# Will this change to a Trainium2 kernel pass its check?

The kernel runs 3 model parts in a row (cnx2, whispe, mpt1b) on the 8 cores of one Trainium2 chip. It is written with Tile and Bass and kept as a source tree under src/, which a build step joins into one file. The check builds it, runs it in the instruction-level simulator with the race detector on, and compares the outputs with a reference. The source before the change passes.

## The change

~~~diff
--- a/src/common/exchange.py
+++ b/src/common/exchange.py
@@ -18,22 +18,12 @@
 class Exchange:
     def __init__(self, k):
         self.k, self.used = k, 0
-        self.block = k.tc.collective(replica_groups=GROUPS, shared_outs=[k.t(b)[:] for b in BUFFERS + deliver.BUFFERS], sems=RING + 28)
+        self.block = k.tc.collective(replica_groups=GROUPS, shared_outs=[k.t(b)[:] for b in BUFFERS + deliver.BUFFERS], sems=RING)
     def __enter__(self):
         self.cc = self.block.__enter__()
         return self
     def __exit__(self, *e):
         return self.block.__exit__(*e)
-    def probe(self, ap, n):
-        sems = self.cc.sems[RING + 7 * n : RING + 7 * n + 7]
-        for arm in self.k.tc.SwitchCoreId([deliver.POOL], n=128):
-            r = arm.logical % 8
-            if r:
-                pid, rid, mask = deliver.route(arm)
-                self.cc.remote_sem_update(sems[r - 1], pid=pid, routing_id=rid, dma_engine_mask=mask & -mask, release_for_reading=[ap] if ap is not None else [])
-            else:
-                for s in sems:
-                    self.cc.wait_inc(s, 1, block_collective=True)
     def slot(self):
         self.used += 1
         return self.cc.sems[self.used % RING]
--- a/src/common/stream.py
+++ b/src/common/stream.py
@@ -6,7 +6,7 @@
     def __init__(self, k):
         self.k, self.turn = k, 0
         self.ring = [k.tc.alloc_semaphore(f"stream_{i}") for i in range(RING)]
-    def window(self, name, entries, after=None):
+    def window(self, name, entries, after=None, trickle=False):
         done = {}
         with self.k.tc.tile_critical(name=f"stream_{name}", done=done) as section:
             if after is not None:
@@ -14,8 +14,10 @@
             for copies in entries:
                 sem = self.ring[self.turn % RING]
                 self.turn += 1
-                for _, out, src in copies:
+                for i, (_, out, src) in enumerate(copies):
                     self.k.sp.dma_start(out, src).then_inc(sem, PER_COPY)
+                    if trickle:
+                        self.k.sp.wait_ge(sem, PER_COPY * (i + 1))
                 tiles = list({id(t): t for t, _, _ in copies}.values())
                 done[(sem, PER_COPY * len(copies))] = tiles
 
--- a/src/mpt1b/plan.py
+++ b/src/mpt1b/plan.py
@@ -8,11 +8,11 @@
     p.add("m_wtmp", [P, 2, 3, COLS], F32, "crit", "norm3")
     p.add("m_top", [P, G], F32, "crit", "norm3")
     p.add("m_wo", [P, 2 * G, COLS], BF, "oproj", "oproj3")
-    turned = (("start", "norm0", "norm0"), ("up", "grn", "grn"), ("up", "turn", "turn"), ("down", "turn", "oproj"))
+    turned = (("start", "norm0", "norm0"), ("up", "grn", "grn"), ("qkv", "crit", "crit"), ("oproj", "crit", "crit"))
     for i, (loaded, begin, end) in enumerate(turned):
         p.add(f"m_k{i}", [P, CHUNKS // 4, RUN, E], BF, loaded, end)
         p.add(f"m_kT{i}", [E, PAIRS // 4, PAST], BF, begin, "scores")
-        p.add(f"m_v{i}", [P, CHUNKS // 4, RUN, E], BF, "norm2" if i < 1 else "ffn", "mix")
+        p.add(f"m_v{i}", [P, CHUNKS // 4, RUN, E], BF, "tail" if i < 1 else "ffn", "mix")
     p.add("m_slope", [PAIRS, 1], BF, "start", "norm1")
     p.add("m_nslope", [PAIRS, 1], F32, "start", "norm1")
     p.add("m_alibi", [PAIRS, PAST + 1], F32, "start", "scores")
@@ -39,6 +39,9 @@
     w = k.t("m_wraw")
     half = lambda n, s: k.ins[f"mpt1b_w_{n}"][s * 1024 : s * 1024 + 1024, :].rearrange("(p g) f -> p g f", p=P)
     return [[(w, w[:, i, s, :, :], half(n, s)) for i, n in enumerate("qkv") for s in range(2)]]
+def value_pieces(k, quarter):
+    t, src = k.t(f"m_v{quarter}"), past(k, "v")[quarter]
+    return [[(t, t[:, c, :, :], src[:, c, :, :]) for c in range(CHUNKS // 4)]]
 def value_loads(k, quarters):
     return [whole(k, f"m_v{i}", past(k, "v")[i]) for i in quarters]
 def project_loads(k):
--- a/src/mpt1b/qkv.py
+++ b/src/mpt1b/qkv.py
@@ -16,12 +16,13 @@
     for i in range(3):
         for hd in range(HPC):
             for g in range(G):
-                k.pe.matmul(ps[:, i * HPC + hd, :], k.t("m_w")[:, g, i, hd * E : hd * E + E], n3[:, :, 8 * g : 8 * g + 8], start=g == 0, stop=g == G - 1)
+                m = k.pe.matmul(ps[:, i * HPC + hd, :], k.t("m_w")[:, g, i, hd * E : hd * E + E], n3[:, :, 8 * g : 8 * g + 8], start=g == 0, stop=g == G - 1)
     q, kk, v = (ps[:, i * HPC : i * HPC + HPC, :] for i in range(3))
     k.act.mul(k.t("m_qT")[:], q, SCALE)
     k.dve.tensor_scalar(k.t("m_qs")[:], q, SCALE, None, MUL)
     k.dve.tensor_tensor(k.t("m_qk")[:].rearrange("p b h -> p h b"), k.t("m_qs")[:], kk, MUL)
     k.act.copy(k.t("m_vT")[:].rearrange("p b h -> p h b"), v)
+    return m
 def residual(k, y):
     own = y[:, :, bass.ds(k.pid_dve % 4 * 16, 16)].rearrange("p r (g j) -> p r g j", j=8)
     k.dve.tensor_copy(k.t("m_y1")[:].rearrange("p g (r j) -> p r g j", j=8), own)
--- a/src/schedule.py
+++ b/src/schedule.py
@@ -47,7 +47,6 @@
         step("dve" if i % 2 else "act")
 def front(k, x):
     k.act.dma_start(k.t("c_taps")[:], cplan.taps(k))
-    x.probe(None, 0)
     k.pid = k.sp.partition_id()
     k.stream.window("front", cplan.front_loads(k) + cplan.up_loads(k) + mplan.key_loads(k, (0,)))
     consts.make(k)
@@ -62,13 +61,10 @@
     conv.selection(k)
     conv.turn(k)
     next(diagonals, None)
-    x.probe(k.t("c_xT")[:], 1)
     consts.make_rest(k)
     halves = conv.convolve(k)
     n = rows.normalize(k, "c_n", halves, slice(0, 96), 1e-6)
-    x.probe(k.t("c_n_n")[:96, :], 2)
     rows.turn(k, n, slice(0, 96), (4, 5), [(k.t("c_h"), slice(0, 96))], runs=True)
-    x.probe(k.t("c_h")[:], 3)
     gather_groups(k, x, pieces(k.t("rx_a"), 2, 96), k.t("c_h"))
     c_ga, c_ba, c_bup, _ = columns.parts(k, "cv", cplan.WIDTHS)
     gains.bias(k, k.t("c_bup")[:], k.t("c_wup"), c_ba, c_bup, 6)
@@ -78,7 +74,7 @@
 def first_layer(k, x, keys):
     alternate(keys[:8])
     def window(after):
-        loads = cplan.down_loads(k) + mplan.key_loads(k, (1, 2))
+        loads = cplan.down_loads(k) + mplan.key_loads(k, (1,))
         k.stream.window("up", loads, after)
     def between():
         finish.bias_rows(k)
@@ -96,7 +92,7 @@
         for i in range(4):
             first = down.down(k, part, half, i, i, i)
             if half == i == 0:
-                k.stream.window("down", wplan.attention_loads(k) + mplan.key_loads(k, (3,)), first)
+                k.stream.window("down", wplan.attention_loads(k), first)
         x.scatter_rows(recv[:, half, :, :].rearrange("p i c -> p (i c)"), part[:, half, :, :].rearrange("p i c -> p (i c)"))
     return finish.begin(k, slice(64, 128), (6, 7))
 def second_layer(k, x, y0, keys):
@@ -104,11 +100,12 @@
     partt, recvt = k.t("c_partt"), k.t("rx_c")[:, :2048].rearrange("p (h i c) -> p h i c", h=2, i=2)
     for half in range(2):
         for i in range(2):
-            down.down(k, partt, half, i, 4 + i, 2 * half + i)
+            last = down.down(k, partt, half, i, 4 + i, 2 * half + i)
     consts.cast(k)
     kcache.alibi(k)
     kcache.mask(k)
     k.pid_dve = k.dve.partition_id()
+    k.stream.window("tail", mplan.value_pieces(k, 0), last, trickle=True)
     qkv.bias(k, b_a, k.t("wm")[:, 32:35], 4)
     for step in gains.scale(k, k.t("w_wqkv")[:].rearrange("p n g e -> p g n e"), g_a):
         step()
@@ -123,9 +120,9 @@
         k.act.copy(k.t("c_y0")[OWN, 512 * half : 512 * half + 512], ps)
     x.scatter_rows(recvt.rearrange("p h i c -> p (h i c)"), partt[:].rearrange("p h i c -> p (h i c)"))
     x.gather_rows(k.t("rx_y0")[:], k.t("c_y0")[64:80, :])
-    alternate(keys[16:28])
+    consts.warm(k, 6, 5)
     last = qkv.project(k, h1T)
-    k.stream.window("attn", wplan.project_loads(k) + wplan.forward_loads(k), last)
+    k.stream.window("attn", wplan.project_loads(k) + wplan.forward_loads(k) + mplan.key_loads(k, (2,)), last)
     qkv.finish(k)
     qkv.turn_v(k, 5)
     attn.attend(k)
@@ -134,47 +131,46 @@
     consts.table(k, GELU)
     gains.bias(k, k.t("w_bup")[:], k.t("w_wup"), b_m, b_up, 7)
     x2 = oproj.begin(k, (0, 1))
+    for step in gains.scale(k, k.t("w_wup"), g_m):
+        step()
+    consts.warm(k, 8, 7)
+    first = oproj.project(k, x2, k.t("rx_mix"))
+    k.stream.window("oproj", mplan.key_loads(k, (3,)) + mplan.weight_loads(k), first)
     yt = finish.begin(k, slice(0, 32), (2, 3))
     for half in range(2):
         finish.sums(k, yt, half, recvt[:, half, :, :])
         k.act.copy(k.t("c_yt")[64:96, 512 * half : 512 * half + 512], yt[half])
-    for step in gains.scale(k, k.t("w_wup"), g_m):
-        step()
-    alternate(keys[28:])
-    first = oproj.project(k, x2, k.t("rx_mix"))
-    k.stream.window("oproj", mplan.weight_loads(k) + mplan.value_loads(k, (0,)), first)
     n = rows.normalize(k, "w_n2", x2, slice(0, 128), 1e-5)
-    rows.turn(k, n, slice(0, 128), (4, 5), [(k.t("w_h2c"), LOW), (k.t("w_h2o"), OWN)])
+    rows.turn(k, n, slice(0, 128), (4, 5), [(k.t("w_h2o"), OWN), (k.t("w_h2c"), LOW)])
+    gather_groups(k, x, pieces(k.t("rx_b"), 2, 64), k.t("w_h2o"))
     ffn.up_crit(k, (2, 3))
     oproj.keep(k, x2)
     ffn.down_crit(k, 6)
     x.scatter_tokens(k.t("rx_crit")[:], k.t("w_partc")[:])
-    gather_groups(k, x, pieces(k.t("rx_b"), 2, 64), k.t("w_h2o"))
     joins = mqkv.joins(k, top, bottom)
-    for step in joins[:4]:
+    alternate(keys[16:24])
+    for step in joins[:3]:
         step()
     y1c = wfinish.begin(k, (0, 1), 0, 8, k.t("pick_b")[:])
     wfinish.crit_sums(k, y1c, k.t("rx_crit")[:])
     n = rows.normalize(k, "w_n3", y1c, slice(0, 8), 1e-5)
     n3T = k.t("w_n3T")
-    rows.turn(k, n, slice(0, 8), (4, 5), [(n3T[:, 0, :, :], slice(0, 8))])
+    rows.turn(k, n, slice(0, 8), (6, 7), [(n3T[:, 0, :, :], slice(0, 8))])
     x.gather(k.t("rx_n3")[:], n3T[:, 0, :, :].rearrange("p g j -> p (g j)"))
     k.act.copy(k.t("w_y1c")[:, 0:512], y1c[0])
     k.dve.tensor_copy(k.t("w_y1c")[:, 512:1024], y1c[1])
     rows.turn(k, k.t("w_y1c")[:], slice(0, 8), (6, 7), [(n3T[:, 1, :, :], slice(0, 8))], runs=True)
     x.gather(k.t("rx_y1")[:], n3T[:, 1, :, :].rearrange("p g j -> p (g j)"))
-    for step in joins[4:]:
+    alternate(keys[24:])
+    for step in joins[3:]:
         step()
 def last_part(k, x):
     h2T, part = pieces(k.t("rx_b"), 2, 64), k.t("w_part")
     recv = k.t("rx_c")[:].rearrange("p (h i c) -> p h i c", h=2, i=4)
-    for f in range(3):
-        first = ffn.up(k, f, h2T, 2 + f % 2)
-        if f == 0:
-            k.stream.window("ffn", mplan.value_loads(k, (1, 2, 3)) + mplan.project_loads(k), first)
-    n3 = k.t("rx_n3")
-    mqkv.qkv(k, n3, 6)
-    ffn.up(k, 3, h2T, 3)
+    for f in range(4):
+        ffn.up(k, f, h2T, 2 + f % 2)
+    first = mqkv.qkv(k, k.t("rx_n3"), 6)
+    k.stream.window("ffn", mplan.value_loads(k, (1, 2, 3)) + mplan.project_loads(k), first)
     consts.table(k, EXP)
     mqkv.residual(k, k.t("rx_y1"))
     deliver.rows(k, x, k.t("tx_0")[:], k.t("c_y0"), 4, k.outs[0][:512, :])
~~~

## Review

The change removes the probe semaphores, adds a trickle window with waits on the sync engine, and moves key, value and weight loads. What order of stages does src/schedule.py set, in its first part?

~~~text
$ cat -n src/schedule.py | sed -n '1,80p'
1	from concourse import mybir
2	from src.cnx2 import conv, down, finish, grn, up
3	from src.cnx2 import plan as cplan
4	from src.common import columns, consts, deliver, exchange, gains, rows
5	from src.common.arena import Arena, Plan
6	from src.common.state import Ctx
7	from src.mpt1b import kcache, mix, scores
8	from src.mpt1b import oproj as moproj
9	from src.mpt1b import plan as mplan
10	from src.mpt1b import qkv as mqkv
11	from src.whispe import attn, ffn, oproj, qkv
12	from src.whispe import finish as wfinish
13	from src.whispe import plan as wplan
14	STAGES = (
15	    "start conv norm0 up grn down tail norm1 turn qkv attn oproj norm2 crit norm3 ffn qkv3 scores softmax mix oproj3 end"
16	).split()
17	OWN, LOW = slice(64, 128), slice(0, 64)
18	EXP, GELU = mybir.ActivationFunctionType.Exp, mybir.ActivationFunctionType.Gelu_apprx_tanh
19	def plan_all():
20	    p = Plan(STAGES)
21	    consts.plan(p)
22	    exchange.plan(p)
23	    deliver.plan(p)
24	    cplan.plan(p)
25	    wplan.plan(p)
26	    mplan.plan(p)
27	    columns.plan(p, "wm", wplan.WIDTHS + mplan.WIDTHS, "norm3")
28	    return p
29	def run(tc, ins, outs):
30	    plan = plan_all()
31	    print("SBUF bytes a partition:", plan.place())
32	    with tc.sbuf_pool(name="arena", bufs=1) as sbuf, tc.psum_pool(name="banks", bufs=1) as psum:
33	        k = Ctx(tc, ins, outs, Arena(plan, sbuf, psum))
34	        with exchange.Exchange(k) as x, tc.manual_schedule():
35	            keys = kcache.turns(k, (4, 5))
36	            front(k, x)
37	            y0 = first_layer(k, x, keys)
38	            second_layer(k, x, y0, keys)
39	            last_part(k, x)
40	def pieces(t, c, n):
41	    return t[:, : c * 32 * n].rearrange("p (c r g t) -> p c r g t", c=c, r=8, g=4)
42	def gather_groups(k, x, out, own):
43	    for c in range(2):
44	        x.gather(out[:, c, :, :, :].rearrange("p r g t -> p r (g t)"), own[:, 4 * c : 4 * c + 4, :].rearrange("p g t -> p (g t)"))
45	def alternate(steps):
46	    for i, step in enumerate(steps):
47	        step("dve" if i % 2 else "act")
48	def front(k, x):
49	    k.act.dma_start(k.t("c_taps")[:], cplan.taps(k))
50	    x.probe(None, 0)
51	    k.pid = k.sp.partition_id()
52	    k.stream.window("front", cplan.front_loads(k) + cplan.up_loads(k) + mplan.key_loads(k, (0,)))
53	    consts.make(k)
54	    conv.offsets(k)
55	    consts.warm(k, 14, 6)
56	    columns.load(k, "cv", cplan.vectors(k), k.act)
57	    kcache.slopes(k, k.act)
58	    vectors = wplan.vectors(k) + mplan.vectors(k)
59	    k.stream.window("small", consts.loads(k) + cplan.residual_loads(k) + cplan.scale_loads(k) + [columns.copies(k, "wm", vectors)])
60	    diagonals = conv.diagonals(k)
61	    next(diagonals)
62	    conv.selection(k)
63	    conv.turn(k)
64	    next(diagonals, None)
65	    x.probe(k.t("c_xT")[:], 1)
66	    consts.make_rest(k)
67	    halves = conv.convolve(k)
68	    n = rows.normalize(k, "c_n", halves, slice(0, 96), 1e-6)
69	    x.probe(k.t("c_n_n")[:96, :], 2)
70	    rows.turn(k, n, slice(0, 96), (4, 5), [(k.t("c_h"), slice(0, 96))], runs=True)
71	    x.probe(k.t("c_h")[:], 3)
72	    gather_groups(k, x, pieces(k.t("rx_a"), 2, 96), k.t("c_h"))
73	    c_ga, c_ba, c_bup, _ = columns.parts(k, "cv", cplan.WIDTHS)
74	    gains.bias(k, k.t("c_bup")[:], k.t("c_wup"), c_ba, c_bup, 6)
75	    for step in gains.scale(k, k.t("c_wup"), c_ga):
76	        step()
77	    consts.table(k, GELU)
78	def first_layer(k, x, keys):
79	    alternate(keys[:8])
80	    def window(after):
~~~

Lines 14-16 give 22 stage names and lines 29-39 run everything under one manual schedule, so emission order matters. Which stages and sizes does src/mpt1b/plan.py give its tiles?

~~~text
$ cat -n src/mpt1b/plan.py | sed -n '1,75p'
1	from src.common import columns
2	from src.common.state import BF, F32, P, whole
3	from src.mpt1b.config import B, CHUNKS, COLS, E, G, HPC, PAIRS, PAST, RUN
4	WIDTHS = (G, G)
5	def plan(p):
6	    p.add("m_wraw", [P, 3, 2, G, COLS], BF, "oproj", "norm3")
7	    p.add("m_w", [P, G, 3, COLS], BF, "crit", "qkv3")
8	    p.add("m_wtmp", [P, 2, 3, COLS], F32, "crit", "norm3")
9	    p.add("m_top", [P, G], F32, "crit", "norm3")
10	    p.add("m_wo", [P, 2 * G, COLS], BF, "oproj", "oproj3")
11	    turned = (("start", "norm0", "norm0"), ("up", "grn", "grn"), ("up", "turn", "turn"), ("down", "turn", "oproj"))
12	    for i, (loaded, begin, end) in enumerate(turned):
13	        p.add(f"m_k{i}", [P, CHUNKS // 4, RUN, E], BF, loaded, end)
14	        p.add(f"m_kT{i}", [E, PAIRS // 4, PAST], BF, begin, "scores")
15	        p.add(f"m_v{i}", [P, CHUNKS // 4, RUN, E], BF, "norm2" if i < 1 else "ffn", "mix")
16	    p.add("m_slope", [PAIRS, 1], BF, "start", "norm1")
17	    p.add("m_nslope", [PAIRS, 1], F32, "start", "norm1")
18	    p.add("m_alibi", [PAIRS, PAST + 1], F32, "start", "scores")
19	    p.add("m_y1", [P, 2, B], BF, "qkv3", "oproj3")
20	    p.add("m_qs", [E, HPC, B], F32, "qkv3", "scores")
21	    p.add("m_qT", [E, HPC, B], BF, "qkv3", "scores")
22	    p.add("m_qk", [E, B, HPC], F32, "qkv3", "scores")
23	    p.add("m_vT", [E, B, HPC], F32, "qkv3", "mix")
24	    p.add("m_sT", [P, PAIRS], F32, "scores", "scores")
25	    p.add("m_s", [PAIRS, PAST + 1], F32, "scores", "softmax")
26	    p.add("m_st", [PAIRS, 4], F32, "scores", "mix")
27	    p.add("m_p", [PAIRS, RUN, RUN, PAST // RUN], BF, "scores", "mix")
28	    p.add("m_pT", [P, RUN, PAIRS], BF, "scores", "mix")
29	    p.add("m_mask", [P, CHUNKS, RUN], BF, "start", "mix")
30	    p.add("m_dg", [PAIRS, PAIRS], F32, "scores", "mix")
31	    p.add("m_new", [E, PAIRS], F32, "mix", "mix")
32	    p.add("m_mix", [E, HPC, B], BF, "mix", "oproj3")
33	    p.add("m_own", [B, COLS], BF, "oproj3", "end")
34	def past(k, name):
35	    return k.ins[f"mpt1b_{name}_past"][:, :, :, :].flatten().rearrange("(q c p j e) -> q p c j e", q=4, p=P, j=RUN, e=E)
36	def key_loads(k, quarters):
37	    return [whole(k, f"m_k{i}", past(k, "k")[i]) for i in quarters]
38	def weight_loads(k):
39	    w = k.t("m_wraw")
40	    half = lambda n, s: k.ins[f"mpt1b_w_{n}"][s * 1024 : s * 1024 + 1024, :].rearrange("(p g) f -> p g f", p=P)
41	    return [[(w, w[:, i, s, :, :], half(n, s)) for i, n in enumerate("qkv") for s in range(2)]]
42	def value_loads(k, quarters):
43	    return [whole(k, f"m_v{i}", past(k, "v")[i]) for i in quarters]
44	def project_loads(k):
45	    return [whole(k, "m_wo", k.ins["mpt1b_w_o"][:, :].rearrange("(g p) f -> p g f", p=P))]
46	def vectors(k):
47	    return [k.ins["mpt1b_g_a"][s * 1024 : s * 1024 + 1024].rearrange("(p n) -> p n", p=P) for s in range(2)]
~~~

The plan gives stages to each tile, and the change lets m_v0 live from tail to mix. Placement in SBUF is decided by the arena. How does src/common/arena.py place tiles by stage, and what does it do with tiles that share bytes?

~~~text
$ cat -n src/common/arena.py | sed -n '1,80p'
1	from concourse import mybir
2	SBUF_BYTES = 207 * 1024
3	BANK = 2048
4	SIZE = {mybir.dt.bfloat16: 2, mybir.dt.float32: 4}
5	class Spec:
6	    def __init__(self, name, shape, dtype, first, last):
7	        self.name, self.shape, self.dtype, self.first, self.last = name, list(shape), dtype, first, last
8	        n = SIZE[dtype]
9	        for d in shape[1:]:
10	            n *= d
11	        self.bytes = -(-n // 32) * 32
12	        self.offset = None
13	    def meets(self, other):
14	        return self.first <= other.last and other.first <= self.last
15	class Plan:
16	    def __init__(self, stages):
17	        self.order = {s: i for i, s in enumerate(stages)}
18	        self.specs = {}
19	    def add(self, name, shape, dtype, first, last):
20	        assert name not in self.specs, name
21	        self.specs[name] = Spec(name, shape, dtype, self.order[first], self.order[last])
22	    def _first_fit(self, order):
23	        done = []
24	        for s in order:
25	            at = 0
26	            for o in sorted((o for o in done if o.meets(s)), key=lambda o: o.offset):
27	                if at + s.bytes <= o.offset:
28	                    break
29	                at = max(at, o.offset + o.bytes)
30	            s.offset = at
31	            done.append(s)
32	        return max(s.offset + s.bytes for s in done)
33	    def place(self):
34	        specs = list(self.specs.values())
35	        keys = (
36	            lambda s: (-(s.last - s.first) * s.bytes, s.name),
37	            lambda s: (-s.bytes, s.first - s.last, s.name),
38	            lambda s: (s.first - s.last, -s.bytes, s.name),
39	            lambda s: (-(s.bytes // 4096), s.first - s.last, s.name),
40	            lambda s: (s.first, -s.last, -s.bytes, s.name),
41	            lambda s: (-s.last, s.first, -s.bytes, s.name),
42	        )
43	        best = min(range(len(keys)), key=lambda i: self._first_fit(sorted(specs, key=keys[i])))
44	        top = self._first_fit(sorted(specs, key=keys[best]))
45	        assert top <= SBUF_BYTES, f"the plan needs {top} bytes of each partition"
46	        return top
47	class Arena:
48	    def __init__(self, plan, sbuf, psum):
49	        self.plan, self.sbuf, self.psum, self.made = plan, sbuf, psum, {}
50	    def get(self, name):
51	        if name not in self.made:
52	            s = self.plan.specs[name]
53	            self.made[name] = self.sbuf.tile(s.shape, s.dtype, name=name, offset=s.offset)
54	        return self.made[name]
55	    def bank(self, first, shape, dtype=mybir.dt.float32, name="ps"):
56	        return self.psum.tile(list(shape), dtype, name=f"{name}_b{first}", offset=first * BANK)
~~~

arena.py lines 13-31 let tiles share bytes when their stages do not meet. The hazard is memory shared by moved loads. The key turns come from kcache.turns. Which banks do they use, and how many steps belong to a quarter?

~~~text
$ cat -n src/mpt1b/kcache.py | sed -n '1,60p'
1	from concourse import mybir
2	from src.common.state import BF, MUL, P, spread
3	from src.mpt1b.config import B, CHUNKS, E, HPC, PAST, RUN
4	GE = mybir.AluOpType.is_ge
5	def turns(k, banks):
6	    def step(n, engine="act"):
7	        quarter, c = n // (CHUNKS // 4), n % (CHUNKS // 4)
8	        kc, kT = k.t(f"m_k{quarter}"), k.t(f"m_kT{quarter}")
9	        ps = k.bank(banks[n % len(banks)], [E, RUN, P], BF, "kturn")
10	        for j in range(RUN):
11	            k.pe.transpose(ps[:, j, :], kc[:, c, j, :], k.t("ident")[:])
12	        out = kT[:, RUN * c : RUN * c + RUN, :].rearrange("p n (j i) -> p j n i", j=RUN)
13	        (k.act.copy if engine == "act" else k.dve.tensor_copy)(out, ps[:].rearrange("p j (n i) -> p j n i", n=RUN))
14	    return [lambda *engine, n=n: step(n, *engine) for n in range(CHUNKS)]
15	def slopes(k, engine):
16	    for h in range(HPC):
17	        engine.dma_start(k.t("m_slope")[h::HPC, :], spread(k.ins["mpt1b_slope"][h : h + 1].unsqueeze(0), [B, 1]))
18	def alibi(k):
19	    a, n = k.t("m_alibi"), k.t("m_nslope")
20	    k.dve.memset(a[:, PAST:], 0.0)
21	    k.pool.iota(a[:, :PAST].rearrange("p (j i) -> p j i", j=RUN), pattern=[[-1, RUN], [-RUN, PAST // RUN]], base=PAST, channel_multiplier=0, allow_small_or_imprecise_dtypes=True)
22	    k.dve.tensor_scalar(n[:], k.t("m_slope")[:], -1.0, None, MUL)
23	    k.dve.tensor_scalar(a[:], a[:], n[:], None, MUL)
24	def mask(k):
25	    m = k.t("m_mask")
26	    k.pool.memset(m[:], 1.0)
27	    for base, sign in ((0, 1), (P // RUN - 1, -1)):
28	        k.pool.affine_select(m[:], m[:], pattern=[[0, CHUNKS], [-sign * (P // RUN), RUN]], compare_op=GE, fill=0.0, base=base, channel_multiplier=sign)
~~~

kcache.py lines 7-14 give one step per chunk, and schedule.py line 35 passes banks 4 and 5. The stages of the tiles of the other two models are needed. Which stages do the tiles of src/whispe/plan.py have?

~~~text
$ grep -rnE 'p\.add\(|=|for ' src/whispe/plan.py
4:WIDTHS = (G, G, G, G, 1, 1, 1, F)
6:    p.add("w_wqkv", [P, 3, G, P], BF, "up", "qkv")
7:    p.add("w_wo", [P, 8, C], BF, "qkv", "oproj")
8:    p.add("w_wup", [P, G, HID], BF, "qkv", "ffn")
9:    p.add("w_wdn", [P, F, C], BF, "qkv", "mix")
10:    p.add("w_bqkv", [P, 3], F32, "start", "qkv")
11:    p.add("w_bup", [P, F], F32, "start", "ffn")
12:    p.add("w_bo", [1, C], BF, "qkv", "oproj")
13:    p.add("w_bd", [1, C], BF, "qkv", "end")
15:    p.add("w_h1", [P, G, OWN], BF, "norm1", "qkv")
16:    for n in "qkv":
17:        p.add(f"w_{n}T", [P, T], BF, "qkv", "attn")
18:    p.add("w_v", [P, R, P], BF, "qkv", "attn")
19:    p.add("w_m", [P, 3, HPC * R], F32, "attn", "attn")
20:    p.add("w_p", [P, R, HPC, T], BF, "attn", "attn")
21:    p.add("w_pT", [P, R, HPC, R, P], BF, "attn", "attn")
22:    p.add("w_rows", [P, R, P], BF, "attn", "attn")
23:    p.add("w_mix", [P, 8, 2, OWN], BF, "attn", "oproj")
24:    p.add("w_x2", [P, C], F32, "oproj", "end")
26:    p.add("w_h2c", [P, G, OWN], BF, "norm2", "crit")
27:    p.add("w_h2o", [P, G, OWN], BF, "norm2", "ffn")
28:    p.add("w_hidc", [P, F, OWN], BF, "crit", "crit")
29:    p.add("w_partc", [P, 512], BF, "crit", "norm3")
30:    p.add("w_y1c", [8, C], BF, "norm3", "end")
32:    p.add("w_n3T", [P, 2, G, 8], BF, "norm3", "qkv3")
33:    p.add("w_hid", [P, F, T], BF, "ffn", "mix")
34:    p.add("w_part", [P, 2, 4, 512], BF, "scores", "end")
35:    p.add("w_y1", [P, C], BF, "end", "end")
37:    w = k.t("w_wqkv")
38:    return [[(w, w[:, i, :, :], k.ins[f"whispe_w_{n}"][:, :].rearrange("(p g) f -> p g f", p=P)) for i, n in enumerate("qkv")]]
41:        whole(k, "w_wo", k.ins["whispe_w_o"][:, :].rearrange("(r p) c -> p r c", p=P)),
47:        whole(k, "w_wup", k.ins["whispe_w_up"][:, :].rearrange("(p g) f -> p g f", p=P)),
48:        whole(k, "w_wdn", k.ins["whispe_w_down"][:, :].rearrange("(p f) c -> p f c", p=P)),
51:    return [columns.view(k, f"whispe_{n}") for n in ("g_a", "b_a", "g_m", "b_m", "b_q", "b_k", "b_v", "b_up")]
~~~

The tiles of the first model overlap the new stages tail, qkv and oproj. What lines does src/cnx2/plan.py hold, with their sizes and stages?

~~~text
$ cat -n src/cnx2/plan.py | sed -n '1,62p'
1	import numpy as np
2	from concourse import bass
3	from concourse.expressions_rust import smax, smin
4	from src.cnx2.config import C, F, G, HALO, HID, OWN, ROWS, T, TAPS
5	from src.common import columns, rows
6	from src.common.state import BF, F32, P, spread, whole
7	WIDTHS = (G, G, F, F)
8	def plan(p):
9	    p.add("c_taps", [P, TAPS, G], BF, "start", "conv")
10	    p.add("c_tapsf", [P, TAPS, G], F32, "start", "conv")
11	    columns.plan(p, "cv", WIDTHS, "grn")
12	    p.add("c_x", [ROWS, C], BF, "start", "conv")
13	    p.add("c_shift", [P, 1], F32, "start", "conv")
14	    p.add("c_iota", [P, ROWS], F32, "start", "conv")
15	    p.add("c_sel", [P, ROWS], BF, "start", "conv")
16	    p.add("c_xT", [P, G, ROWS], BF, "conv", "conv")
17	    p.add("c_diag", [P, G, TAPS, P], BF, "start", "conv")
18	    rows.plan(p, "c_n", "conv", "norm0")
19	    p.add("c_h", [P, G, OWN], BF, "norm0", "up")
20	    p.add("c_wup", [P, G, HID], BF, "start", "up")
21	    p.add("c_bup", [P, F], F32, "start", "up")
22	    p.add("c_wdn", [P, F, C], BF, "start", "tail")
23	    p.add("c_ls", [P, C], BF, "start", "grn")
24	    p.add("c_lrow", [1, C], BF, "start", "grn")
25	    p.add("c_brow", [1, C], F32, "up", "grn")
26	    p.add("c_bhi", [1, C], BF, "up", "attn")
27	    p.add("c_blo", [1, C], BF, "up", "attn")
28	    p.add("c_xr", [P, C], BF, "start", "attn")
29	    p.add("c_hid", [P, F, T], BF, "up", "tail")
30	    p.add("c_junk", [P, 384], BF, "up", "up")
31	    p.add("c_ss", [P, 2, F], F32, "up", "grn")
32	    p.add("c_g", [P, 24], F32, "up", "grn")
33	    p.add("c_part", [P, 2, 4, 512], BF, "down", "norm1")
34	    p.add("c_partt", [P, 2, 2, 512], BF, "tail", "attn")
35	    p.add("c_y0", [P, C], BF, "norm1", "scores")
36	    p.add("c_yt", [P, C], BF, "attn", "scores")
37	def front_loads(k):
38	    first = smin(smax(k.pid * OWN - HALO, 0), T - ROWS)
39	    shift = np.array([[3.0]] + [[0.0]] * 6 + [[-3.0]], np.float32)
40	    table = k.nc.inline_tensor(shift, name="cnx2_shift")
41	    return [
42	        whole(k, "c_x", k.ins["cnx2_x"][bass.ds(first, ROWS), :]),
43	        whole(k, "c_shift", spread(table[bass.ds(k.pid, 1), :], [P, 1])),
44	    ]
45	def up_loads(k):
46	    return [whole(k, "c_wup", k.ins["cnx2_w_up0"][:, :].rearrange("(p g) f -> p g f", p=P))]
47	def scale_loads(k):
48	    return [
49	        whole(k, "c_ls", spread(k.ins["cnx2_ls0"][:].unsqueeze(0), [P, C])),
50	        whole(k, "c_lrow", k.ins["cnx2_b_down0"][:].unsqueeze(0)),
51	    ]
52	def down_loads(k):
53	    return [whole(k, "c_wdn", k.ins["cnx2_w_down0"][:, :].rearrange("(p f) c -> p f c", p=P))]
54	def residual_loads(k):
55	    x, r = k.ins["cnx2_x"], k.t("c_xr")
56	    return [[(r, r[16 * at : 16 * at + 16, :], x[bass.ds(k.pid * 16 + 128 * i, 16), :]) for at, i in enumerate((4, 5, 4, 5, 0, 1, 2, 3))]]
57	def taps(k):
58	    return k.ins["cnx2_taps0"][:, :].rearrange("j (p g) -> p j g", p=P)
59	def vectors(k):
60	    return [columns.view(k, f"cnx2_{n}") for n in ("g_a0", "b_a0", "b_up0", "grn0")]
~~~

cnx2/plan.py lines 26-36 end c_bhi, c_blo, c_xr and c_partt at attn, yet finish.begin for yt now follows the oproj window. Which of these do the functions of src/cnx2/finish.py read?

~~~text
$ cat -n src/cnx2/finish.py | sed -n '1,45p'
1	from src.common import fold
2	from src.common.state import F32, MUL, P, SUB
3	def bias_rows(k):
4	    row, hi, lo = k.t("c_brow"), k.t("c_bhi"), k.t("c_blo")
5	    k.dve.tensor_tensor(row[:], k.t("c_lrow")[:], k.t("c_ls")[0:1, :], MUL)
6	    k.act.copy(hi[:], row[:])
7	    k.dve.tensor_tensor(lo[:], row[:], hi[:], SUB)
8	def begin(k, rows, banks):
9	    halves, n = [], rows.stop - rows.start
10	    ones = k.t("ones_b")[:, :n]
11	    for h, bank in enumerate(banks):
12	        ps = k.bank(bank, [P, 512], F32, "fold")[64 : 64 + n, :]
13	        at = slice(512 * h, 512 * h + 512)
14	        fold.start(k, ps, (ones, k.t("c_bhi")[:, at]), (ones, k.t("c_blo")[:, at]), (k.t("ident")[:, rows], k.t("c_xr")[:, at]))
15	        halves.append(ps)
16	    return halves
17	def sums(k, halves, h, recv):
18	    n = halves[h].shape[0]
19	    fold.rows(k, halves[h], recv, k.t("pick_q")[:, :, :n])
~~~

finish.py line 14 reads c_bhi, c_blo and c_xr, whose stage ends at attn, and the changed order puts that read behind the oproj window that writes m_k3 and m_wraw from stage oproj. If their bytes meet, what does Tile do with a tile placed by offset over one that is read later?

~~~text
$ grep -rnE 'offset=|manual_schedule|after its release|released tile|overlapping tile' docs/trainium-docs/programming-models/02-tile.md
(library or docs, not printed)
~~~

By 02-tile.md line 48, a tile placed by offset gets its first write after the last use of whichever tiles were written before it on bytes it covers. That can open a cycle if m_k3, ended at crit but read by keys[24:] in norm3, shares bytes with a norm3 tile. Placement needs every constant and every remaining plan line. What sizes do the config files give?

~~~text
$ grep -rnE '^[A-Z][A-Z0-9_, ]* = [^(]|add\((f?"(c_|w_|[^cmwr])|name|f"\{)|\.plan\(' src
src/mpt1b/kcache.py:4:GE = mybir.AluOpType.is_ge
src/mpt1b/config.py:1:B, C, HEADS, E, PAST = 64, 2048, 16, 128, 128
src/mpt1b/config.py:2:G = C // 256
src/mpt1b/config.py:3:HPC = HEADS // 8
src/mpt1b/config.py:4:PAIRS = B * HPC
src/mpt1b/config.py:5:COLS = C // 8
src/mpt1b/config.py:6:EPS = 1e-5
src/mpt1b/config.py:7:SCALE = 0.088388348
src/mpt1b/config.py:8:RUN = 4
src/mpt1b/config.py:9:CHUNKS = PAIRS // RUN
src/mpt1b/config.py:10:SHARDS = {
src/mpt1b/scores.py:4:EXP = mybir.ActivationFunctionType.Exp
src/mpt1b/qkv.py:4:COPY = mybir.ActivationFunctionType.Copy
src/cnx2/grn.py:4:COPY = mybir.ActivationFunctionType.Copy
src/cnx2/config.py:1:T, C, H, TAPS = 768, 1024, 4096, 7
src/cnx2/config.py:2:G = C // 128
src/cnx2/config.py:3:OWN = T // 8
src/cnx2/config.py:4:HALO = TAPS // 2
src/cnx2/config.py:5:ROWS = OWN + 2 * HALO
src/cnx2/config.py:6:HID = H // 8
src/cnx2/config.py:7:F = HID // 128
src/cnx2/config.py:8:HEAD_TILES, TAIL_TILES = 4, 2
src/cnx2/config.py:9:EPS = 1e-6
src/cnx2/config.py:10:SHARDS = {
src/cnx2/plan.py:9:    p.add("c_taps", [P, TAPS, G], BF, "start", "conv")
src/cnx2/plan.py:10:    p.add("c_tapsf", [P, TAPS, G], F32, "start", "conv")
src/cnx2/plan.py:11:    columns.plan(p, "cv", WIDTHS, "grn")
src/cnx2/plan.py:12:    p.add("c_x", [ROWS, C], BF, "start", "conv")
src/cnx2/plan.py:13:    p.add("c_shift", [P, 1], F32, "start", "conv")
src/cnx2/plan.py:14:    p.add("c_iota", [P, ROWS], F32, "start", "conv")
src/cnx2/plan.py:15:    p.add("c_sel", [P, ROWS], BF, "start", "conv")
src/cnx2/plan.py:16:    p.add("c_xT", [P, G, ROWS], BF, "conv", "conv")
src/cnx2/plan.py:17:    p.add("c_diag", [P, G, TAPS, P], BF, "start", "conv")
src/cnx2/plan.py:18:    rows.plan(p, "c_n", "conv", "norm0")
src/cnx2/plan.py:19:    p.add("c_h", [P, G, OWN], BF, "norm0", "up")
src/cnx2/plan.py:20:    p.add("c_wup", [P, G, HID], BF, "start", "up")
src/cnx2/plan.py:21:    p.add("c_bup", [P, F], F32, "start", "up")
src/cnx2/plan.py:22:    p.add("c_wdn", [P, F, C], BF, "start", "tail")
src/cnx2/plan.py:23:    p.add("c_ls", [P, C], BF, "start", "grn")
src/cnx2/plan.py:24:    p.add("c_lrow", [1, C], BF, "start", "grn")
(143 lines in all)
~~~

Which sizes and stages have the remaining plans of src/whispe?

~~~text
$ grep -rnE '(plan|p)\.(add\((f|name|"(tx|d_|out|pick)|[a-z])|plan)|(rows|columns)\.plan|p\.add\(f|p\.add\(name|^(T|R|HPC|C|HEADS|HID|F|OWN|H|G|E|WIDTHS|POOL|ROWS)\b.*=' src/whispe
src/whispe/config.py:1:T, C, H, HEADS, E = 512, 1024, 4096, 16, 64
src/whispe/config.py:2:G = C // 128
src/whispe/config.py:3:OWN = T // 8
src/whispe/config.py:4:HPC = HEADS // 8
src/whispe/config.py:5:HID = H // 8
src/whispe/config.py:6:F = HID // 128
src/whispe/config.py:7:R = T // 128
src/whispe/plan.py:4:WIDTHS = (G, G, G, G, 1, 1, 1, F)
src/whispe/plan.py:14:    rows.plan(p, "w_n1", "norm1", "norm1")
src/whispe/plan.py:17:        p.add(f"w_{n}T", [P, T], BF, "qkv", "attn")
src/whispe/plan.py:25:    rows.plan(p, "w_n2", "norm2", "norm2")
src/whispe/plan.py:31:    rows.plan(p, "w_n3", "norm3", "norm3")
~~~

The w_n3 tiles are written by the row code, so which tiles and engines do normalize and turn in src/common/rows.py use?

~~~text
$ cat -n src/common/rows.py | sed -n '1,45p'
1	from concourse import mybir
2	from src.common.state import ADD, BF, F32, MUL, P, POW, SUB
3	IDENTITY = mybir.ActivationFunctionType.Identity
4	def plan(p, name, first, last):
5	    p.add(f"{name}_st", [P, 16], F32, first, last)
6	    p.add(f"{name}_n", [P, 1024], BF, first, last)
7	def normalize(k, name, halves, at, eps, fill=None):
8	    st, n = k.t(f"{name}_st"), k.t(f"{name}_n")
9	    stats, mean, var, rstd, shift = st[at, 0:12], st[at, 12:13], st[at, 13:14], st[at, 14:15], st[at, 15:16]
10	    for i, h in enumerate(halves):
11	        k.dve.bn_stats(stats[:, 6 * i : 6 * i + 6], h)
12	    if fill:
13	        fill()
14	    k.dve.bn_aggr(st[at, 12:14], stats.rearrange("p (c s) -> p c s", s=6))
15	    k.dve.tensor_scalar(var, var, eps, None, ADD)
16	    k.pool.tensor_tensor(rstd, var, k.t("minus_half")[at, :], POW)
17	    k.dve.scalar_tensor_tensor(shift, mean, -1.0, rstd, MUL, MUL)
18	    k.act.activation(n[at, 512:1024], halves[1], IDENTITY, bias=shift, scale=rstd)
19	    k.dve.tensor_scalar(n[at, 0:512], halves[0], mean, rstd, SUB, MUL)
20	    return n[at, :]
21	def turn(k, rows, at, banks, outs, runs=False):
22	    n = rows.shape[0]
23	    ident = k.t("ident")[at, at]
24	    for i, bank in enumerate(banks):
25	        ps = k.bank(bank, [P, 4, n], BF, "turn")
26	        for j in range(4):
27	            g = 4 * i + j
28	            k.pe.transpose(ps[:, j, :], rows[:, g * P : (g + 1) * P] if runs else rows[:, g::8], ident)
29	        for out, cols in outs:
30	            (k.act.copy if i else k.dve.tensor_copy)(out[:, 4 * i : 4 * i + 4, :], ps[:, :, cols])
~~~

rows.py lines 5-6 plan a 64-byte and a 2048-byte tile under each name, thus w_n3_st and w_n3_n at norm3, and it shows the turn's transposes on pe, as in keys[24:]. With the areas of arena.py line 36 m_k3 falls by hand at 174080, w_n3_n at 141312; but c_bhi (104448) and c_blo (106496) lie in m_wraw, 86016 to 110592. Line 48 of 02-tile.md makes the write of m_wraw wait for the last use of c_bhi and c_blo. The window is a tile_critical section, so does a section itself hold later code of pe back, under a manual schedule?

~~~text
$ cat -n docs/trainium-docs/programming-models/02-tile.md | sed -n '172,206p'
(library or docs, not printed)
~~~

Lines 184-206 of 02-tile.md show that a manual schedule, inside its region, fixes the order on each listed engine by itself, or on every engine where none is listed as here, and that the compile ends in a deadlock where an instruction waits for a pool slot whose sole release is written behind it on its own engine. The section on sp waiting for later pe reads of c_bhi and c_blo therefore likely closes no cycle. Columns.py, fold.py and oproj.py stayed unread. Does the changed kernel pass the check?

## Verdict

1. The change drops the probes, trickles m_v0 on sp, and moves key turns, loads, the h2o gather and finish.begin.
2. keys[24:] read m_k3 after the norm3 turn, though its plan ends at crit. Sharing bytes with w_n3_n would make a cycle on pe. First fit by duration times bytes likely gives m_k3 174080 to 182272, w_n3_n 141312 to 143360 and w_y1c 145408 to 147456, so none meet.
3. The risk that weighs most: finish.py line 14 reads c_bhi (104448) and c_blo (106496) after the oproj window emits m_wraw (86016 to 110592). Line 48 of 02-tile.md makes the first write wait for their last use. That holds sp, while those pe reads follow oproj.project, which needs nothing of this window; no cycle likely.
4. Still open: columns.py, fold.py, and the banks inside oproj.project and ffn.py were not read, and the placement was summed by hand for the first sort key.

Forecast: passes.

## The check

~~~text
tile_stack_cnx2_whispe_mpt1b.py: 33 modules, 1136 lines
Relative error of output 0 in the simulator: 2.846e-03
Relative error of output 1 in the simulator: 4.496e-03
Relative error of output 2 in the simulator: 5.552e-03
1 passed
~~~

## What the pass rests on

The changed kernel passed with relative errors up to 5.552e-03, so the forecast of passes held, without showing why. The hand placement puts m_k2 at 141312 and w_n3_n on the same bytes, which the order of keys[16:24] guards. Does the log print the arena's top?

~~~text
$ grep -rnE 'SBUF bytes|Deadlock|passed|warn' check.log
(not printed)
~~~

The log prints 197248 bytes a partition. The order of alternate(keys[16:24]) ahead of the w_n3 norm is taken as the guard. Does moving these turns behind the n3 turn on pe stop the kernel, and with which message?

In schedule.py alternate(keys[16:24]) reads m_k2 on pe before w_n3_n is written. By the hand placement m_k2 has bytes 141312 to 149504 and w_n3_n likely 141312 to 143360, which plan.py allows because m_k2 ends at crit. With the turns behind rows.turn of w_n3_n, the write of w_n3_n waits for the last pe read of m_k2, which stands on pe behind transposes that need w_n3_n. The build should find this cycle and stop with a scheduler deadlock.

~~~diff
--- a/src/schedule.py
+++ b/src/schedule.py
@@ -148,7 +148,6 @@
     ffn.down_crit(k, 6)
     x.scatter_tokens(k.t("rx_crit")[:], k.t("w_partc")[:])
     joins = mqkv.joins(k, top, bottom)
-    alternate(keys[16:24])
     for step in joins[:3]:
         step()
     y1c = wfinish.begin(k, (0, 1), 0, 8, k.t("pick_b")[:])
@@ -161,7 +160,7 @@
     k.dve.tensor_copy(k.t("w_y1c")[:, 512:1024], y1c[1])
     rows.turn(k, k.t("w_y1c")[:], slice(0, 8), (6, 7), [(n3T[:, 1, :, :], slice(0, 8))], runs=True)
     x.gather(k.t("rx_y1")[:], n3T[:, 1, :, :].rearrange("p g j -> p (g j)"))
-    alternate(keys[24:])
+    alternate(keys[16:])
     for step in joins[3:]:
         step()
 def last_part(k, x):
~~~

The build likely stops with a Tile scheduler deadlock about tile slots, naming w_n3_n or another norm3 tile that waits for the release of m_k2; no simulator run starts.

~~~text
tile_stack_cnx2_whispe_mpt1b.py: 33 modules, 1135 lines
E   concourse.bass_interp.DeadlockException: Deadlock detected!
E   Tile m_v1_1493 (needed by I-2539, InstRemoteWaitInc from src/common/stream.py:11) is waiting for a slot of tag 'offset=86016 bytes=8192 bufs=1 align_bytes=32' of pool 'arena' (bufs=1); live tiles on the bytes of that tag's free slots: m_wraw_1112.
E   Tile w_n3_st_1244 (needed by I-1246, InstBNStats from src/common/rows.py:11) is waiting for a slot of tag 'offset=143360 bytes=64 bufs=1 align_bytes=32' of pool 'arena' (bufs=1); live tiles on the bytes of that tag's free slots: m_k2_855.
E   If tiles on the same bytes must be live at the same time, give one of them other bytes, for example with offset= or a larger ring window.
Core 0 deadlocked waiting for tile slot m_v1_1493 (space=SB, bytes=1048576, tag=Some("offset=86016 bytes=8192 bufs=1 align_bytes=32_arena_95")) in I-2539
Core 0 deadlocked waiting for tile slot w_n3_st_1244 (space=SB, bytes=8192, tag=Some("offset=143360 bytes=64 bufs=1 align_bytes=32_arena_95")) in I-1246
(cores stuck: [0]; every core's waits and its program are in check.log)
1 failed
~~~

## Why

In src/schedule.py the changed kernel calls alternate(keys[16:24]), whose transposes read m_k2 on pe, before rows.normalize writes w_n3_st and w_n3_n, and it passed. With those turns moved behind both norm3 turns, the build stopped in Tile's scheduler: w_n3_st, at offset 143360, waited for bytes on which m_k2 was live. In that version the last reads of m_k2 stood on pe behind transposes of w_n3_n, whose values come through w_n3_st, which closes the cycle. The message also shows m_v1 waiting on m_wraw. The runs do not isolate the dropped probes, the trickle waits, or the reads of c_bhi and c_blo behind the oproj window. The kernel passed with the last turn of m_k2 written ahead of the w_n3 normalization, as in the source before the change, and failed with it written behind.

Read before the verdict: src/schedule.py:1-80, src/mpt1b/plan.py:1-75, src/common/arena.py:1-80, src/mpt1b/kcache.py:1-60, src/cnx2/plan.py:1-62, src/cnx2/finish.py:1-45, src/common/rows.py:1-45, docs/trainium-docs/programming-models/02-tile.md:172-206.
